# Will this change to a Trainium2 kernel pass its check?

The kernel runs 3 model parts in a row (bertb, ebf, cerebras) on the 8 cores of one Trainium2 chip. It is written with Tile and Bass and kept as a source tree under src/, which a build step joins into one file. The check builds it, runs it in the instruction-level simulator with the race detector on, and compares the outputs with a reference. The source before the change passes.

## The change

~~~diff
--- a/src/bertb/load.py
+++ b/src/bertb/load.py
@@ -10,8 +10,13 @@
 def projections(p):
     for name in ("k", "q", "v"):
         w, src = p.new("bertb.w" + name), p.ins["bertb_w_" + name][:, :].rearrange("(c k) n -> k c n", k=PARTS)
-        p.sp.dma_start(out=w[:, :, 0:64], in_=src[:, :, bass.ds(p.pid * 64, 64)])
-        p.sp.dma_start(out=w[:, :, 64:128], in_=src[:, :, bass.ds(p.pair * 64 + 512, 64)])
+        p.queue.dma_start(out=w[:, :, 0:64], in_=src[:, :, bass.ds(p.pid * 64, 64)])
+        p.queue.dma_start(out=w[:, :, 64:128], in_=src[:, :, bass.ds(p.pair * 64 + 512, 64)])
+def output_projection(p):
+    wo, src = p.new("bertb.wo"), p.ins["bertb_w_o"]
+    p.sp.dma_start(out=wo[0:64, :, :], in_=src[0:512, :].rearrange("(r d) n -> d r n", d=64))
+    for odd in range(2):
+        p.sp.dma_start(out=wo[64:128, odd::2, :], in_=src[512:768, :].rearrange("(r d) n -> d r n", d=64))
 def residuals(p):
     for part, lo in ((MAIN, SPLIT), (HEAD, 0)):
         p.sp.dma_start(out=p.new("bertb.x_" + part.name)[:], in_=p.ins["bertb_x"][bass.ds(p.pid * part.rows + lo, part.rows), :])
--- a/src/bertb/mix.py
+++ b/src/bertb/mix.py
@@ -5,12 +5,12 @@
     return exchange.Round(p, [p.new("bertb.mixT_" + part.name)[:] for part in (MAIN, HEAD)]).open()
 def send(p, r, part):
     r.all_to_all(p.get("bertb.stage_" + part.name)[:], "R p (S t) -> S p R t", t=part.rows)
-def project(p, bank, stream, part, wide):
+def project(p, bank, part, wide):
     name, n, mixT = part.name, part.rows, p.get("bertb.mixT_" + part.name)
     ps = wide.next([1024], parts=n)
     terms = [(p.get("ident")[:n, :n], p.get("bertb.x_" + name)[:]), bank.term(p, "b_o", n)]
-    wo = [stream.take(f"bertb.wo{i}") for i in range(2)]
-    rows(p, ps, terms + [(mixT[:, r, :], wo[r // 4][:, r % 4, :]) for r in range(8)], D)
+    wo = p.get("bertb.wo")
+    rows(p, ps, terms + [(mixT[:, r, :], wo[:, r, :]) for r in range(8)], D)
     return ps
 def normal(p, part, ps):
     norm.normal_rows(p, p.new("bertb.z_" + part.name), ps, part.rows)
--- a/src/bertb/plan.py
+++ b/src/bertb/plan.py
@@ -25,17 +25,9 @@
     for name in ("b_o", "b_down", "g_m", "b_m"):
         bank.add(name, "bertb_" + name, 0, D)
     return bank
-def wo_source(half):
-    def source(p):
-        src, r0 = p.ins["bertb_w_o"], 4 * half
-        out = [((slice(0, 64), slice(None), slice(None)), src[r0 * 64 : (r0 + 4) * 64, :].rearrange("(r d) n -> d r n", d=64))]
-        shared = src[512 + r0 * 32 : 512 + r0 * 32 + 128, :].rearrange("(r d) n -> d r n", d=64)
-        return out + [((slice(64, 128), slice(odd, 4, 2), slice(None)), shared) for odd in range(2)]
-    return source
 def loads():
-    out = [Load(f"bertb.wo{i}", [4, D], wo_source(i)) for i in range(2)]
-    out += [Load("bertb.up", [KC * FF], packed_source("bertb_w_up", 4), slots=4)]
-    return out + [Load(f"bertb.down{i}", [KC, D], rows_source("bertb_w_down", i * KC, KC)) for i in range(4)]
+    up = Load("bertb.up", [KC * FF], packed_source("bertb_w_up", 4), slots=4)
+    return [up] + [Load(f"bertb.down{i}", [KC, D], rows_source("bertb_w_down", i * KC, KC)) for i in range(4)]
 def bufs():
     b = []
     def add(key, free, first, last, dtype=BF16, **kw):
@@ -46,6 +38,7 @@
         add(name, [KC, 128], "b.load", "b.qkv")
     for name in ("qT", "kA", "kB"):
         add(name, [TOKENS], "b.load", "b.attn")
+    add("wo", [8, D], "b.load", "b.mix")
     add("qB", [TOKENS // 2], "b.qkv", "b.attn")
     add("v", [QT, 128], "b.qkv", "b.attn")
     add("p", [TOKENS], "b.attn", "b.attn", slots=3)
--- a/src/cerebras/attention.py
+++ b/src/cerebras/attention.py
@@ -5,17 +5,24 @@
 def emit(p, cols, ring):
     qT, kT, v, stage = (p.get("cerebras.qT"), p.get("cerebras.kT"), p.get("cerebras.v"), p.new("cerebras.stage"))
     causal, shared = p.get("cerebras.causal"), p.get("cerebras.causal_b")
-    units = [(qT[:, 0, t * PARTS : (t + 1) * PARTS], 0, causal[:, t, :], [(4 * t, None)]) for t in range(QT)]
-    units.append((p.get("cerebras.qB")[:], 1, shared[:], [(0, constants.EVEN), (4, constants.ODD)]))
-    for q, head, mask, places in units:
-        s, probs, pT, scratch, mix = (ring.next([TOKENS]), p.new("cerebras.p"), p.new("cerebras.pT"), p.new("cerebras.s"), p.new("cerebras.mix"))
-        p.pe.matmul(s[:], lhsT=q, rhs=kT[:, head, :], start=True, stop=True)
-        total = exp_rows_biased(p, probs[:], s[:], mask, scratch[:], PARTS, scratch[:])
-        transpose_probs(p, ring, probs, pT[:], PARTS, PARTS, range(QT), "dve")
-        o = ring.next([PARTS])
+    units = [(p.get("cerebras.qB")[:], 1, shared[:], [(0, constants.EVEN), (4, constants.ODD)])]
+    units += [(qT[:, 0, t * PARTS : (t + 1) * PARTS], 0, causal[:, t, :], [(4 * t, None)]) for t in range(QT)]
+    probs, totals, scores = ([], [], [])
+    for q, head, mask, _ in units:
+        scores.append(ring.next([TOKENS]))
+        p.pe.matmul(scores[-1][:], lhsT=q, rhs=kT[:, head, :], start=True, stop=True)
+    for (q, head, mask, _), s in zip(units, scores):
+        probs.append(p.new("cerebras.p"))
+        totals.append(exp_rows_biased(p, probs[-1][:], s[:], mask, PARTS))
+    outs = []
+    for (q, head, mask, _), x in zip(units, probs):
+        pT, o = p.new("cerebras.pT"), ring.next([PARTS])
+        transpose_probs(p, ring, x, pT[:], PARTS, PARTS, range(QT), "dve")
         weighted_rows(p, o[:], lambda i: pT[:, i, :], lambda i: v[:, i, head * 128 : (head + 1) * 128], QT)
+        outs.append(o)
+    for (q, head, mask, places), o, total in zip(units, outs, totals):
+        mix, oT = p.new("cerebras.mix"), ring.next([PARTS], BF16)
         p.dve.tensor_scalar(out=mix[:], in0=o[:], scalar1=inverse(p, total, PARTS), scalar2=None, op0=ALU.mult)
-        oT = ring.next([PARTS], BF16)
         p.pe.transpose(oT[:], mix[:], p.get("ident")[:])
         for at, keep in places:
             put(p, stage[:, at : at + 4, head, :], oT[:].rearrange("p (s t) -> p s t", t=OWN), cols.col(p, f"v{head}"), keep)
--- a/src/cerebras/plan.py
+++ b/src/cerebras/plan.py
@@ -65,7 +65,6 @@
         add(name, [2, TOKENS], "qkv", "attn")
     add("qB", [PARTS], "qkv", "attn")
     add("v", [QT, 256], "qkv", "attn")
-    add("s", [TOKENS], "attn", "attn", F32, slots=3)
     add("p", [TOKENS], "attn", "attn", slots=3)
     add("pT", [QT, PARTS], "attn", "attn", slots=3)
     add("mix", [PARTS], "attn", "attn", slots=3)
--- a/src/common/constants.py
+++ b/src/common/constants.py
@@ -28,7 +28,7 @@
     p.pool.memset(p.new("neg_half")[:], -0.5)
 def load_masks(p):
     table = p.nc.inline_tensor(mask_table(), name="core_masks")
-    p.sp.dma_start(out=p.new("masks")[:], in_=table[bass.ds(p.pid, 1), :, :].rearrange("a p c -> (a p) c"))
+    p.queue.dma_start(out=p.new("masks")[:], in_=table[bass.ds(p.pid, 1), :, :].rearrange("a p c -> (a p) c"))
 def mask(p, column, lo=0, hi=PARTS, n=1):
     return p.get("masks")[lo:hi, column : column + n]
 
--- a/src/common/program.py
+++ b/src/common/program.py
@@ -6,9 +6,9 @@
         self.flip = 0
     def stage(self, name):
         self.arena.now = name
-    def read_index(self):
-        self.pid = self.sp.partition_id()
-        self.pair = self.nc.s_assert_within(self.pid >> 1, 0, 3)
+    def read_index(self, engine):
+        pid = engine.partition_id()
+        self.pid, self.pair, self.queue = pid, self.nc.s_assert_within(pid >> 1, 0, 3), engine
     def evac_engine(self):
         self.flip ^= 1
         return "dve" if self.flip else "act"
--- a/src/common/softmax.py
+++ b/src/common/softmax.py
@@ -1,9 +1,9 @@
 from src.common.types import ALU, AF, BF16, F32, PARTS
-def exp_rows_biased(p, probs, scores, bias, scratch, rows, flat):
+def exp_rows_biased(p, probs, scores, bias, rows):
     top = p.small.tile([PARTS, 1], F32, name="top")
-    p.dve.tensor_tensor_reduce(out=scratch, in0=scores, in1=bias, op0=ALU.add, op1=ALU.min, scale=-1.0, scalar=1e30, accum_out=top[:rows, :])
+    p.dve.tensor_tensor_reduce(out=scores, in0=scores, in1=bias, op0=ALU.add, op1=ALU.min, scale=-1.0, scalar=1e30, accum_out=top[:rows, :])
     total = p.small.tile([PARTS, 1], F32, name="total")
-    p.act.activation(probs, flat, AF.Exp, bias=top[:rows, :], scale=-1.0, accum_out=total[:rows, :])
+    p.act.activation(probs, scores, AF.Exp, bias=top[:rows, :], scale=-1.0, accum_out=total[:rows, :])
     return total[:rows, :]
 def inverse(p, total, rows):
     inv = p.small.tile([PARTS, 1], F32, name="inv")
--- /dev/null
+++ b/src/common/warm.py
@@ -0,0 +1,5 @@
+def warm(p, n, bank):
+    ps, moving = p.arena.banks(bank, [512], name="warm"), p.get("ident")[:].unsqueeze(1).to_broadcast([128, 4, 128])
+    for _ in range(n):
+        p.pe.matmul(ps[:].rearrange("p (a b) -> p a b", a=4), lhsT=p.get("ident")[:], rhs=moving, start=True, stop=True)
+
--- a/src/ebf/attention.py
+++ b/src/ebf/attention.py
@@ -22,10 +22,10 @@
     c, pos = h // 2, stream.take(f"ebf.pos{h // 6}")
     q, k_all = p.get("ebf.qO" if h % 2 else "ebf.qE"), p.get("ebf.k_all")[:].rearrange("p r (c t) -> p r c t", t=OWN)
     halves = lambda x: x.rearrange("p (i t) -> p i t", i=2)
-    s, probs, scratch = ring.next([2, 512], parts=COLS), p.new("ebf.p"), p.new("ebf.s")
+    s, probs = ring.next([2, 512], parts=COLS), p.new("ebf.p")
     for i in range(2):
         p.pe.matmul(s[:, i, :HALF], lhsT=q[:, c, :], rhs=k_all[:, 4 * i : 4 * i + 4, c, :], start=True, stop=True)
-    total = exp_rows_biased(p, probs[:], s[:, :, :HALF], halves(pos[:, h % 6, :]), halves(scratch[:]), COLS, scratch[:])
+    total = exp_rows_biased(p, halves(probs[:]), s[:, :, :HALF], halves(pos[:, h % 6, :]), COLS)
     if h % 6 == 5:
         stream.done(f"ebf.pos{h // 6}")
     return probs, total
--- a/src/ebf/plan.py
+++ b/src/ebf/plan.py
@@ -22,8 +22,8 @@
 def loads():
     out = [Load("ebf." + key, [KC * D], packed_source("ebf_w_" + key[1])) for key in ("wk", "wv", "wq")]
     out += [Load(f"ebf.in{2 - i}", [KC, FF], packed_cols_source("ebf_w_in", (1 - i) * FF, FF), slots=2) for i in range(2)]
-    out += [Load(f"ebf.out{i}", [KC, D], rows_source("ebf_w_out", i * KC, KC)) for i in range(2)]
-    out += [Load(f"ebf.pos{i}", [HEADS // 2, TOKENS], position_source(i), parts=COLS) for i in range(2)]
+    pos = [Load(f"ebf.pos{i}", [HEADS // 2, TOKENS], position_source(i), parts=COLS) for i in range(2)]
+    out += pos[:1] + [Load(f"ebf.out{i}", [KC, D], rows_source("ebf_w_out", i * KC, KC)) for i in range(2)] + pos[1:]
     half = lambda i: Load(f"ebf.merge{i}", [KC, D], rows_source("ebf_w_merge", i * KC, KC))
     out += [half(1), Load("ebf.wo", [KC * D], packed_source("ebf_w_o")), half(0)]
     out += [Load("ebf.mup", [KC * FF], packed_source("ebf_w_mup", 2), slots=2)]
@@ -41,7 +41,7 @@
         return out + [(rows(HALO + OWN, COLS), view(0, HALO)[:, :, bass.ds(before, TOKENS)])]
     return source
 def taps():
-    cols = Columns("taps", "b.load", "b.qkv", "e.attn")
+    cols = Columns("taps", "b.load", "b.mix", "b.ffn")
     cols.add("taps", TAPS * FC, matrix("ebf_taps"))
     cols.add("merge_taps", MERGE_TAPS * FC, matrix("ebf_merge_taps"))
     return cols
@@ -49,19 +49,19 @@
     b = []
     def add(key, free, first, last, dtype=BF16, **kw):
         b.append(Buf("ebf." + key, free, dtype, first, last, **kw))
-    add("diag", [TAPS * FC, 128], "b.attn", "e.attn")
-    add("merge_diag", [MERGE_TAPS * FC, 128], "b.attn", "e.merge")
+    add("diag", [TAPS * FC, 128], "b.ffn", "e.attn")
+    add("merge_diag", [MERGE_TAPS * FC, 128], "b.ffn", "e.merge")
     add("z", [D], "e.front", "e.front", parts=OWN)
     add("ends", [2, KC, HALO], "e.front", "e.front")
-    add("edges", [8, 2 * KC * HALO], "b.ffn", "e.kv")
+    add("edges", [8, 2 * KC * HALO], "e.front", "e.kv")
     add("pick", [2, KC * HALO, 8], "e.kv", "e.kv", F32)
     add("halo", [2, KC * HALO], "e.kv", "e.kv", F32)
     add("hA", [KC, COLS], "e.front", "e.kv")
     add("hG", [KC, COLS], "e.front", "e.gate")
     add("k_own", [KC, OWN], "e.kv", "e.kv")
     add("v_own", [D], "e.kv", "e.kv", parts=OWN)
-    add("k_all", [8, KC * OWN], "b.ffn", "e.attn")
-    add("v_all", [8, D], "b.ffn", "e.attn", parts=OWN)
+    add("k_all", [8, KC * OWN], "e.front", "e.attn")
+    add("v_all", [8, D], "e.front", "e.attn", parts=OWN)
     add("qE", [KC, COLS], "b.attn", "e.attn")
     add("qO", [KC, COLS], "b.attn", "e.attn")
     add("gate", [FC, COLS], "e.gate", "e.attn")
@@ -70,7 +70,6 @@
     add("gated", [FC, NEAR], "e.attn", "e.attn")
     add("pair", [FC, NEAR], "e.attn", "e.merge")
     add("merged", [FC, OWN], "e.attn", "e.merge")
-    add("s", [TOKENS], "e.attn", "e.attn", F32, parts=COLS, slots=2)
     add("p", [TOKENS], "e.attn", "e.attn", parts=COLS, slots=2)
     add("pT", [8, COLS], "e.attn", "e.attn", parts=OWN, slots=2)
     add("mix", [D], "e.attn", "e.merge", parts=COLS)
--- a/src/schedule.py
+++ b/src/schedule.py
@@ -23,6 +23,8 @@
 from src.common.program import Program
 from src.common.stream import Stream
 from src.common.types import BF16
+from src.common.warm import warm
+from src.common.weave import Filler
 from src.common.weave import run as run_all
 from src.common.weave import weave
 from src.ebf import attention as ebf_attention
@@ -68,27 +70,28 @@
             cerebras(p, stream, cols[2], banks[2], narrow, spreads[1])
 def load(p, stream, cols, banks, taps):
     bertb_load.inputs(p)
-    p.read_index()
+    p.read_index(p.act)
     bertb_load.projections(p)
+    cols[0].load(p, p.act)
+    constants.load_masks(p)
     constants.emit(p)
     bertb_qkv.clear(p)
+    warm(p, 8, 5)
+    bertb_load.output_projection(p)
+    stream.start()
+    p.read_index(p.sp)
     taps.load(p, p.pool)
-    cols[0].load(p, p.sp)
-    constants.load_masks(p)
-    stream.start()
-    bertb_load.residuals(p)
     for b in banks:
         b.emit(p, p.pool)
     cols[1].load(p, p.pool)
     cols[2].load(p, p.sp)
+    bertb_load.residuals(p)
 def bertb(p, stream, cols, bank, taps, narrow, wide):
     p.stage("b.qkv")
     bertb_qkv.emit(p, cols[0], narrow)
-    taps.turn(p, 7)
     p.stage("b.attn")
     r, lanes = bertb_mix.open_round(p), Lanes(p, "bertb")
     ebf_front.clear_queries(p)
-    ebf_front.diagonals(p, taps, "ebf.diag", "taps", TAPS * FC, FC)
     for part in PARTS_HERE:
         p.new("bertb.mix_" + part.name)
         p.new("bertb.stage_" + part.name)
@@ -96,34 +99,36 @@
     bertb_mix.send(p, r, MAIN)
     bertb_mix.send(p, r, HEAD)
     r.close()
-    ebf_front.diagonals(p, taps, "ebf.merge_diag", "merge_taps", MERGE_TAPS * FC, FC)
     p.stage("b.mix")
     bertb_qkv.spread_norm_rows(p, bank, narrow)
-    cols[1].turn(p, 3)
-    cols[2].turn(p, 3)
-    bertb_mix.normal(p, MAIN, bertb_mix.project(p, bank, stream, MAIN, wide))
-    rows = bertb_mix.project(p, bank, stream, HEAD, wide)
-    stream.done("bertb.wo0", "bertb.wo1")
+    for c in (taps, cols[1], cols[2]):
+        c.turn(p, 3)
+    bertb_mix.normal(p, MAIN, bertb_mix.project(p, bank, MAIN, wide))
+    rows = bertb_mix.project(p, bank, HEAD, wide)
     bertb_mix.turn(p, cols[0], MAIN, narrow)
     bertb_mix.normal(p, HEAD, rows)
     p.stage("b.ffn")
+    ebf_front.diagonals(p, taps, "ebf.diag", "taps", TAPS * FC, FC)
     run_all(bertb_ffn.up(p, cols[0], stream, MAIN, narrow))
     bertb_mix.turn(p, cols[0], HEAD, narrow)
+    run_all(bertb_ffn.up(p, cols[0], stream, HEAD, narrow))
+    stream.done("bertb.up")
+    stream.hold()
     run_all(bertb_ffn.down_main(p, bank, stream, wide))
+    ebf_front.diagonals(p, taps, "ebf.merge_diag", "merge_taps", MERGE_TAPS * FC, FC)
 def ebf(p, stream, all_cols, banks, narrow, wide, spread):
     cols, bank = all_cols[1], banks[1]
+    p.stage("e.front")
     y0 = [bertb_out.tensor(p, part) for part in PARTS_HERE]
     r = ebf_kv.open_round(p, bertb_out.places(*y0))
     spread.emit(p, p.nc.inline_tensor(cerebras_tables.average(64), name="average64"))
-    p.stage("e.front")
     ebf_front.normal(p)
-    run_all(bertb_ffn.up(p, all_cols[0], stream, HEAD, narrow))
-    stream.done("bertb.up")
-    stream.hold()
+    head = Filler(bertb_ffn.down_head(p, banks[0], stream, narrow, spread))
+    head.some(22)
     ebf_front.own(p, r, cols, narrow)
     p.stage("e.kv")
     arrived = ebf_kv.emit(p, r, cols, bank, stream, wide, narrow)
-    run_all(bertb_ffn.down_head(p, banks[0], stream, narrow, spread))
+    head.rest()
     stream.done(*(f"bertb.down{i}" for i in range(4)))
     ebf_front.halo(p, cols)
     ebf_gate.queries(p, cols, stream, narrow)
@@ -140,7 +145,6 @@
     cerebras_tables.consts(p)
     ebf_merge.finish(p, cols, stream, BankRing(p.arena, [2, 3, 4, 5], "m"))
     bertb_out.store(p, *y0)
-    stream.hold()
     p.stage("e.mlp")
     ebf_mlp.emit(p, cols, bank, stream, wide, narrow)
 def cerebras(p, stream, cols, bank, narrow, spread):
@@ -148,17 +152,20 @@
     y1_rows = ebf_out.rows(p)
     r = cerebras_front.open_round(p, y1_rows)
     spread.emit(p, p.nc.inline_tensor(cerebras_tables.average(32), name="average32"))
-    stream.resume(cerebras_front.emit(p, r, narrow))
+    cerebras_front.emit(p, r, narrow)
+    warm(p, 20, 7)
     cerebras_front.spread(p, cols)
     p.stage("c.qkv")
+    cerebras_qkv.emit(p, cols, stream, narrow)
     ebf_out.send(p, r)
-    cerebras_qkv.emit(p, cols, stream, narrow)
     cerebras_front.residual(p, y1_rows)
     p.stage("c.attn")
     cerebras_attention.emit(p, cols, narrow)
     cerebras_mix.send(p, r)
+    warm(p, 16, 7)
     p.stage("c.mix")
     cerebras_mix.emit(p, r, cols, bank, stream, narrow, spread)
+    warm(p, 16, 7)
     p.stage("c.ffn")
     ebf_out.store(p, y1_rows)
     cerebras_ffn.emit(p, r, cols, stream, BankRing(p.arena, [0, 1], "f"))
~~~

## Review

The change moves loads between queues, drops scratch tiles, moves work between stages and adds a warm helper. What does src/schedule.py fix as order before the change, from the imports into the bertb stage?

~~~text
$ cat -n src/schedule.py | sed -n '20,99p'
20	from src.common.arena import Arena, BankRing, Buf
21	from src.common.blocked import Blocked
22	from src.common.lanes import Lanes
23	from src.common.program import Program
24	from src.common.stream import Stream
25	from src.common.types import BF16
26	from src.common.weave import run as run_all
27	from src.common.weave import weave
28	from src.ebf import attention as ebf_attention
29	from src.ebf import front as ebf_front
30	from src.ebf import gate as ebf_gate
31	from src.ebf import kv as ebf_kv
32	from src.ebf import merge as ebf_merge
33	from src.ebf import mlp as ebf_mlp
34	from src.ebf import out as ebf_out
35	from src.ebf import plan as ebf_plan
36	from src.ebf.config import FC, MERGE_TAPS, TAPS
37	STAGES = ["b.load", "b.qkv", "b.attn", "b.mix", "b.ffn", "e.front", "e.kv", "e.gate", "e.attn", "e.merge", "e.mlp"]
38	STAGES += ["c.front", "c.qkv", "c.attn", "c.mix", "c.ffn", "c.out"]
39	ENGINES = {getattr(mybir.EngineType, name) for name in ("PE", "Activation", "DVE", "Pool", "SP")}
40	def hand_over():
41	    return [
42	        Buf("y0.main", [768], BF16, "b.ffn", "e.merge", parts=96),
43	        Buf("y0.head", [384], BF16, "e.kv", "e.merge"),
44	        Buf("y1.own", [768], BF16, "e.mlp", "c.qkv", parts=96),
45	    ]
46	def all_loads():
47	    return bertb_plan.loads() + ebf_plan.loads() + cerebras_plan.loads()
48	def run(tc, ins, outs):
49	    cols = [bertb_plan.columns(), ebf_plan.columns(), cerebras_plan.columns()]
50	    banks = [bertb_plan.row_bank(), ebf_plan.row_bank(), cerebras_plan.row_bank()]
51	    bufs = constants.bufs(STAGES[0], STAGES[-1]) + Stream.bufs(STAGES[0], STAGES[-1]) + hand_over()
52	    bufs += bertb_plan.bufs() + ebf_plan.bufs() + cerebras_plan.bufs()
53	    taps = ebf_plan.taps()
54	    spreads = Blocked("average64", 64, 768, "b.ffn", "e.kv"), Blocked("average32", 32, 1536, "c.front", "c.ffn")
55	    for x in (*cols, *banks, taps, *spreads):
56	        bufs += x.bufs()
57	    arena = Arena(tc, STAGES, bufs)
58	    with tc.sbuf_pool(name="small", bufs=6) as small, tc.sbuf_pool(name="arena", bufs=1) as sbuf, tc.psum_pool(name="banks", bufs=1) as psum:
59	        arena.open(sbuf, psum)
60	        p = Program(tc, ins, outs, arena)
61	        p.small = small
62	        stream = Stream(p, all_loads())
63	        narrow, wide = BankRing(arena, [0, 1, 2, 3], "n"), BankRing(arena, [4, 6], "w")
64	        with tc.manual_schedule(engines=ENGINES):
65	            load(p, stream, cols, banks, taps)
66	            bertb(p, stream, cols, banks[0], taps, narrow, wide)
67	            ebf(p, stream, cols, banks, narrow, wide, spreads[0])
68	            cerebras(p, stream, cols[2], banks[2], narrow, spreads[1])
69	def load(p, stream, cols, banks, taps):
70	    bertb_load.inputs(p)
71	    p.read_index()
72	    bertb_load.projections(p)
73	    constants.emit(p)
74	    bertb_qkv.clear(p)
75	    taps.load(p, p.pool)
76	    cols[0].load(p, p.sp)
77	    constants.load_masks(p)
78	    stream.start()
79	    bertb_load.residuals(p)
80	    for b in banks:
81	        b.emit(p, p.pool)
82	    cols[1].load(p, p.pool)
83	    cols[2].load(p, p.sp)
84	def bertb(p, stream, cols, bank, taps, narrow, wide):
85	    p.stage("b.qkv")
86	    bertb_qkv.emit(p, cols[0], narrow)
87	    taps.turn(p, 7)
88	    p.stage("b.attn")
89	    r, lanes = bertb_mix.open_round(p), Lanes(p, "bertb")
90	    ebf_front.clear_queries(p)
91	    ebf_front.diagonals(p, taps, "ebf.diag", "taps", TAPS * FC, FC)
92	    for part in PARTS_HERE:
93	        p.new("bertb.mix_" + part.name)
94	        p.new("bertb.stage_" + part.name)
95	    bertb_attention.emit(p, cols[0], lanes, bertb_attention.units(MAIN) + bertb_attention.units(HEAD))
96	    bertb_mix.send(p, r, MAIN)
97	    bertb_mix.send(p, r, HEAD)
98	    r.close()
99	    ebf_front.diagonals(p, taps, "ebf.merge_diag", "merge_taps", MERGE_TAPS * FC, FC)
~~~

schedule.py lines 54 to 68 show one arena, one stream and narrow banks 0 to 3. A first hazard is the new cerebras attention holding three tiles at once; which shapes and bank counts does src/cerebras/attention.py have?

~~~text
$ cat -n src/cerebras/attention.py | sed -n '1,26p'
1	from src.cerebras.config import OWN, QT, TOKENS
2	from src.common import constants
3	from src.common.softmax import exp_rows_biased, inverse, transpose_probs, weighted_rows
4	from src.common.types import ALU, BF16, PARTS
5	def emit(p, cols, ring):
6	    qT, kT, v, stage = (p.get("cerebras.qT"), p.get("cerebras.kT"), p.get("cerebras.v"), p.new("cerebras.stage"))
7	    causal, shared = p.get("cerebras.causal"), p.get("cerebras.causal_b")
8	    units = [(qT[:, 0, t * PARTS : (t + 1) * PARTS], 0, causal[:, t, :], [(4 * t, None)]) for t in range(QT)]
9	    units.append((p.get("cerebras.qB")[:], 1, shared[:], [(0, constants.EVEN), (4, constants.ODD)]))
10	    for q, head, mask, places in units:
11	        s, probs, pT, scratch, mix = (ring.next([TOKENS]), p.new("cerebras.p"), p.new("cerebras.pT"), p.new("cerebras.s"), p.new("cerebras.mix"))
12	        p.pe.matmul(s[:], lhsT=q, rhs=kT[:, head, :], start=True, stop=True)
13	        total = exp_rows_biased(p, probs[:], s[:], mask, scratch[:], PARTS, scratch[:])
14	        transpose_probs(p, ring, probs, pT[:], PARTS, PARTS, range(QT), "dve")
15	        o = ring.next([PARTS])
16	        weighted_rows(p, o[:], lambda i: pT[:, i, :], lambda i: v[:, i, head * 128 : (head + 1) * 128], QT)
17	        p.dve.tensor_scalar(out=mix[:], in0=o[:], scalar1=inverse(p, total, PARTS), scalar2=None, op0=ALU.mult)
18	        oT = ring.next([PARTS], BF16)
19	        p.pe.transpose(oT[:], mix[:], p.get("ident")[:])
20	        for at, keep in places:
21	            put(p, stage[:, at : at + 4, head, :], oT[:].rearrange("p (s t) -> p s t", t=OWN), cols.col(p, f"v{head}"), keep)
22	def put(p, out, x, bias, keep):
23	    if keep is None:
24	        p.dve.tensor_scalar(out=out, in0=x, scalar1=bias, scalar2=None, op0=ALU.add)
25	    else:
26	        p.dve.tensor_scalar(out=out, in0=x, scalar1=bias, scalar2=constants.mask(p, keep), op0=ALU.add, op1=ALU.mult)
~~~

Cerebras attention takes scores, transposes and outputs from four narrow banks; it calls transpose_probs and weighted_rows. How many ring banks does transpose_probs take for each unit?

~~~text
$ cat -n src/common/softmax.py | sed -n '1,22p'
1	from src.common.types import ALU, AF, BF16, F32, PARTS
2	def exp_rows_biased(p, probs, scores, bias, scratch, rows, flat):
3	    top = p.small.tile([PARTS, 1], F32, name="top")
4	    p.dve.tensor_tensor_reduce(out=scratch, in0=scores, in1=bias, op0=ALU.add, op1=ALU.min, scale=-1.0, scalar=1e30, accum_out=top[:rows, :])
5	    total = p.small.tile([PARTS, 1], F32, name="total")
6	    p.act.activation(probs, flat, AF.Exp, bias=top[:rows, :], scale=-1.0, accum_out=total[:rows, :])
7	    return total[:rows, :]
8	def inverse(p, total, rows):
9	    inv = p.small.tile([PARTS, 1], F32, name="inv")
10	    p.dve.reciprocal(inv[:rows, :], total)
11	    return inv[:rows, :]
12	def transpose_probs(p, ring, probs, out, rows, parts, tiles, engine):
13	    ps = ring.next([len(tiles), rows], BF16, parts)
14	    for i, t in enumerate(tiles):
15	        p.pe.transpose(ps[:, i, :], probs[:rows, t * parts : (t + 1) * parts], p.get("ident")[:rows, :rows])
16	    if engine == "dve":
17	        p.dve.tensor_copy(out, ps[:])
18	    else:
19	        p.act.copy(out, ps[:])
20	def weighted_rows(p, out, probs_t, values, tiles):
21	    for i in range(tiles):
22	        p.pe.matmul(out, lhsT=probs_t(i), rhs=values(i), start=i == 0, stop=i == tiles - 1)
~~~

softmax.py line 13 takes one ring bank per transpose_probs, so in the changed cerebras loops the fourth-step reuse may put a later output on a live one. Does BankRing.next simply advance, and is nothing released by hand?

~~~text
$ cat -n src/common/arena.py | sed -n '70,82p'
70	    def banks(self, bank, free, dtype=F32, parts=PARTS, name="ps"):
71	        size = width(dtype)
72	        for n in free:
73	            size *= n
74	        assert bank * BANK + size <= 8 * BANK, (name, bank, free)
75	        return self.psum.tile([parts, *free], dtype, name=f"{name}_b{bank}", offset=bank * BANK)
76	class BankRing:
77	    def __init__(self, arena, banks, name):
78	        self.arena, self.list, self.name, self.n = arena, list(banks), name, 0
79	    def next(self, free, dtype=F32, parts=PARTS):
80	        bank = self.list[self.n % len(self.list)]
81	        self.n += 1
82	        return self.arena.banks(bank, free, dtype, parts, f"{self.name}{len(free)}")
~~~

BankRing.next takes a tile on the next bank of its list and releases nothing by hand; unit count in cerebras attention depends on QT. What are TOKENS, QT and OWN in src/cerebras/config.py?

~~~text
$ cat -n src/cerebras/config.py | sed -n '1,8p'
1	TOKENS, D, HEADS, HD, FF = 256, 1536, 12, 128, 6144
2	KC = D // 128
3	OWN, BLOCKS, SPAN = 32, 4, 384
4	FF_OWN = FF // 8
5	FC = FF_OWN // 128
6	QT = TOKENS // 128
7	SCALE = 0.088388348
8	MASKED = -1e30
~~~

The config gives TOKENS 256, hence QT 2 and three units; what a second tile at the offset of a live tile does is decided by Tile. Which files and lines of docs speak of release, offset, overlap or manual_schedule?

~~~text
$ grep -rnE 'manual_schedule|offset=|overlap|releas' docs
(library or docs, not printed)
~~~

The docs grep pointed to 02-tile.md lines 29 to 61, and to lines 184 and 194 on manual_schedule; line 184 keeps listed engines in written order. What does an overlapping offset tile wait for, according to the docs?

~~~text
$ cat -n docs/trainium-docs/programming-models/02-tile.md | sed -n '26,105p'
(library or docs, not printed)
~~~

02-tile.md line 48 says that the first write of a tile placed with offset= waits until tiles previously written there have been used for the last time, which makes the cerebras bank reuse a likely cycle. head.some(22) now runs part of down_head in e.front, while y0.head in schedule.py line 43 starts at e.kv. Where does src/bertb/ffn.py allocate its tiles and yield?

~~~text
$ cat -n src/bertb/ffn.py | sed -n '1,44p'
1	from src.bertb.config import D, FC, HEAD, KC, MAIN
2	from src.common import norm
3	from src.common.linear import evac, features, rows_pieces
4	from src.common.types import AF
5	def up(p, cols, stream, part, ring):
6	    name, n = part.name, part.rows
7	    hT, hid = p.get("bertb.hT_" + name), p.new("bertb.hid_" + name)
8	    w = stream.take("bertb.up")[:].rearrange("q (c n) -> q c n", c=KC)
9	    for m in range(FC):
10	        ps = ring.next([n])
11	        features(p, ps[:], lambda k: w[:, k, m * 128 : (m + 1) * 128], lambda k: hT[:, k, :], KC)
12	        evac(p, hid[:, m, :], ps[:], bias=cols.col(p, "b_up", m), func=AF.Gelu_apprx_tanh)
13	        yield
14	def down_main(p, bank, stream, wide):
15	    n, hT, hid = MAIN.rows, p.get("bertb.hT_main"), p.get("bertb.hid_main")
16	    ps, w = wide.next([1024], parts=n), [stream.take(f"bertb.down{i}") for i in range(4)]
17	    terms = [bank.term(p, "b_down", n)] + [(hid[:, k, :], w[k // KC][:, k % KC, :]) for k in range(FC)]
18	    yield from rows_pieces(p, ps, terms, D, residual(p, hT))
19	    mean, rstd = norm.row_stats(p, [ps[:, 0:384], ps[:, 384:768]], n)
20	    gain, bias = p.get("bertb.gain"), p.get("bertb.bias")
21	    norm.normalize_affine(p, p.new("y0.main")[:], ps[:, :D], mean, rstd, gain[:n, :], bias[:n, :], p.new("bertb.t_main")[:])
22	def residual(p, hT):
23	    for c in range(KC):
24	        first = -(-(512 - c) // KC)
25	        for lo, hi in ((0, first), (first, 128)):
26	            yield hT[:, c, :], p.get("ident")[:, lo:hi], slice(KC * lo + c, KC * (hi - 1) + c + 1, KC)
27	def down_head(p, bank, stream, ring, spread):
28	    n, hT, hid = HEAD.rows, p.get("bertb.hT_head"), p.get("bertb.hid_head")
29	    ps, w = ring.next([512]), [stream.take(f"bertb.down{i}") for i in range(4)]
30	    ones, row = bank.term(p, "b_down", n)
31	    terms = [(ones, lambda cols: row[:, cols])]
32	    terms += [(hid[:, k, :], lambda cols, k=k: w[k // KC][:, k % KC, cols]) for k in range(FC)]
33	    out = ps[:, : spread.span]
34	    pieces = spread.rows(p, out, terms)
35	    next(pieces)
36	    for c in range(KC):
37	        per = spread.span // KC
38	        for j in range(spread.blocks):
39	            tile = out[j * n : (j + 1) * n, c :: KC]
40	            p.pe.matmul(tile, lhsT=hT[:, c, :], rhs=p.get("ident")[:, j * per : (j + 1) * per], start=False, stop=False, skip_group_check=True, tile_position=(0, j * n))
41	    yield from pieces
42	    mean, rstd = norm.spread_stats(p, ring, out, p.get(spread.key)[:])
43	    gain, bias, t = p.get("bertb.gain_head"), p.get("bertb.bias_head"), p.new("bertb.t_head")
44	    norm.normalize_affine(p, p.new("y0.head")[:], out, mean, rstd, gain[:], bias[:], t[:])
~~~

The y0.head tile starts at e.kv, after the last yield of down_head. down_head holds one narrow bank across ebf_front.own, and ebf_kv.emit runs with narrow before head.rest. How many narrow banks does src/ebf/kv.py take?

~~~text
$ cat -n src/ebf/kv.py | sed -n '1,20p'
1	from src.common import exchange
2	from src.common.linear import evac, features, rows
3	from src.ebf.config import D, HALO, KC, OWN
4	def open_round(p, y0_places):
5	    return exchange.Round(p, [p.new("ebf." + key)[:] for key in ("edges", "k_all", "v_all")] + y0_places).open()
6	def emit(p, r, cols, bank, stream, wide, ring):
7	    hA = p.get("ebf.hA")
8	    wk, wv = (stream.take("ebf." + key)[:].rearrange("q (c n) -> q c n", c=KC) for key in ("wk", "wv"))
9	    k_own, v_own = p.new("ebf.k_own"), p.new("ebf.v_own")
10	    own = lambda k: hA[:, k, HALO : HALO + OWN]
11	    for m in range(KC):
12	        ps = ring.next([OWN])
13	        features(p, ps[:], lambda k: wk[:, k, m * 128 : (m + 1) * 128], own, KC)
14	        evac(p, k_own[:, m, :], ps[:], bias=cols.col(p, "b_k", m))
15	    r.gather(k_own[:].rearrange("p c t -> p (c t)"))
16	    ps = wide.next([1024], parts=OWN)
17	    rows(p, ps, [bank.term(p, "b_v", OWN)] + [(own(k), wv[:, k, :]) for k in range(KC)], D)
18	    stream.done("ebf.wk", "ebf.wv")
19	    evac(p, v_own[:], ps[:, :D])
20	    return r.gather(v_own[:])
~~~

kv.py line 12 takes KC narrow banks before head.rest; down_head yields from spread.rows, whose piece count decides whether head.some(22) ends before the bank is released. How many pieces and yields does src/common/blocked.py make?

~~~text
$ cat -n src/common/blocked.py | sed -n '1,19p'
1	from src.common.arena import Buf
2	from src.common.types import F32, PARTS
3	class Blocked:
4	    def __init__(self, key, own, width, first, last):
5	        self.key, self.own, self.blocks, self.span = key, own, PARTS // own, width * own // PARTS
6	        self.first, self.last = first, last
7	    def bufs(self):
8	        return [Buf(self.key, [PARTS], F32, self.first, self.last)]
9	    def emit(self, p, table):
10	        p.sp.dma_start(out=p.new(self.key)[:], in_=table[:, :])
11	    def cols(self, j):
12	        return slice(j * self.span, (j + 1) * self.span)
13	    def rows(self, p, out, terms):
14	        for i, (stationary, moving) in enumerate(terms):
15	            for j in range(self.blocks):
16	                at = slice(j * self.own, (j + 1) * self.own)
17	                tile = (stationary.base_partition(), j * self.own)
18	                p.pe.matmul(out[at, : self.span], lhsT=stationary, rhs=moving(self.cols(j)), start=i == 0, stop=i == len(terms) - 1, tile_position=tile)
19	            yield
~~~

blocked.py yields once per term and ffn.py line 35 takes the first, and kv.py line 12 takes KC banks before head.rest, so kv likely meets the live down_head bank. What is FC in the bertb config, which decides whether head.some(22) leaves terms over?

~~~text
$ grep -rnE = src/bertb/config.py
1:TOKENS, D, HEADS, HD, FF = 1280, 768, 12, 64, 3072
2:KC, FC = D // 128, FF // 128
3:SPLIT = 512
4:QT = TOKENS // 128
5:SCALE = 0.125
8:        self.name, self.tile, self.tiles, self.rows, self.at = name, tile, tiles, rows, at
9:        self.half = tiles // 2
10:        self.lo, self.hi = tile * 128, (tile + tiles) * 128
11:MAIN = Part("main", 4, 6, 96, 0)
12:HEAD = Part("head", 0, 4, 64, 3)
13:PARTS_HERE = (MAIN, HEAD)
~~~

FC is 24 in bertb; the kv loop in src/ebf/kv.py line 11 runs KC times. What is KC for ebf, and with it how far does kv turn the narrow ring?

~~~text
$ grep -rnE = src/ebf/config.py
1:TOKENS, D, HEADS, HD, FF = 768, 768, 12, 64, 1536
2:KC, FC = D // 128, FF // 128
3:OWN, HALO = 96, 4
4:COLS = OWN + 2 * HALO
5:NEAR = OWN + 2
6:SPAN = 2 * TOKENS - 1
7:SCALE = 0.125
8:TAPS, MERGE_TAPS = 7, 3
~~~

KC is 6 in ebf. Memory stays open, and stream takes after the dropped second hold also stay open. Does the changed kernel stop on the narrow PSUM banks?

## Verdict

1. The change splits bertb down_head with Filler: 22 pieces before ebf_front.own, the rest after ebf_kv.emit. It also splits cerebras attention into loops. narrow keeps banks 0 to 3 (schedule.py 63).
2. Before, down_head ran whole after kv, and each cerebras unit took four banks in turn (s, transposes, o, oT), finishing with each.
3. Tile's waits guard a bank, as before the change: the first write of a tile placed with offset= waits until every tile previously written there has been used for the last time (02-tile.md 48). The engines listed in manual_schedule issue in written order (line 184).
4. down_head has 1 + 24 terms; line 35 takes one, so 24 yields exceed 22 and its bank x stays live. kv takes KC, 6, more banks from the ring of four before head.rest, so it takes x again. That PE matmul waits for the last use of x, which needs matmuls of head.rest that PE issues later. This cycle weighs most.
5. Cerebras has QT 2, three units. From k: scores k to k+2, outputs k+3, k+5, k+7; the first oT, k+9, lies on the second output's bank k+5. PE's transpose waits for the second mix on DVE, which stands behind the first put, which waits for that transpose.
6. The stage limit of y0.head (e.kv) fits, since the head ends after kv. The indexed act loads precede read_index(p.sp). Open: memory, stream takes, later ring order.
7. The build likely stops in a deadlock.

Forecast: deadlock.

## The check

~~~text
tile_stack_bertb_ebf_cerebras.py: 44 modules, 1640 lines
E   concourse.bass_interp.DeadlockException: Deadlock detected!
E   Tile n1_b3_1836 (needed by I-1837, InstMatmult from src/common/linear.py:7) is waiting for a slot of tag 'offset=6144 bytes=2048 bufs=1 align_bytes=32' of pool 'banks' (bufs=1); all of that tag's slots are held by n1_b3_1738.
E   If the tiles on a line above must be live at the same time, raise bufs= for their tag or give some of them another tag.
E   If tiles on the same bytes must be live at the same time, give one of them other bytes, for example with offset= or a larger ring window.
Core 0 deadlocked waiting for tile slot n1_b3_1836 (space=PSUM, bytes=262144, tag=Some("offset=6144 bytes=2048 bufs=1 align_bytes=32_banks_101")) in I-1837
(cores stuck: [0]; every core's waits and its program are in check.log)
1 failed
~~~

## Finding the cause

The build stopped in a deadlock: the message names n1_b3_1836, written by linear.py line 7, waiting for bank 3 held by n1_b3_1738. Which waits does check.log give for these two tiles?

~~~text
$ grep -rnE '1738|1836|I-1837|ffn\.py|kv\.py' check.log
2:Core 0, ins I-1838, InstMatmult from src/common/linear.py:7 deadlocked waiting for instruction I-1837, InstMatmult from src/common/linear.py:7 to start in instruction I-1838
31:Core 0, ins I-1869, InstMatmult from src/common/linear.py:7 deadlocked waiting for instruction I-1837, InstMatmult from src/common/linear.py:7 to start in instruction I-1869
34:Core 0, ins I-1870, InstMatmult from src/common/linear.py:7 deadlocked waiting for instruction I-1837, InstMatmult from src/common/linear.py:7 to start in instruction I-1870
36:Core 0, ins I-1871, InstMatmult from src/common/linear.py:7 deadlocked waiting for instruction I-1837, InstMatmult from src/common/linear.py:7 to start in instruction I-1871
38:Core 0, ins I-1872, InstMatmult from src/common/linear.py:7 deadlocked waiting for instruction I-1837, InstMatmult from src/common/linear.py:7 to start in instruction I-1872
40:Core 0, ins I-1873, InstMatmult from src/common/linear.py:7 deadlocked waiting for instruction I-1837, InstMatmult from src/common/linear.py:7 to start in instruction I-1873
42:Core 0, ins I-1874, InstMatmult from src/common/linear.py:7 deadlocked waiting for instruction I-1837, InstMatmult from src/common/linear.py:7 to start in instruction I-1874
45:Core 0, ins I-1875, InstTensorScalarPtr from src/common/linear.py:27 deadlocked waiting for instruction I-1837, InstMatmult from src/common/linear.py:7 to start in instruction I-1875
5011:Core 0, ins I-3455, InstTensorScalarPtr from src/cerebras/qkv.py:21 deadlocked waiting for instruction I-3395, InstTensorScalarPtr from src/common/linear.py:23 to complete in instruction I-3455
5012:Core 0, ins I-3455, InstTensorScalarPtr from src/cerebras/qkv.py:21 deadlocked waiting for instruction I-3453, InstTensorCopy from src/common/linear.py:26 to start in instruction I-3455
5013:Core 0, ins I-3456, InstTensorScalarPtr from src/cerebras/qkv.py:22 deadlocked waiting for instruction I-3455, InstTensorScalarPtr from src/cerebras/qkv.py:21 to complete in instruction I-3456
5014:Core 0, ins I-3456, InstTensorScalarPtr from src/cerebras/qkv.py:22 deadlocked waiting for instruction I-3395, InstTensorScalarPtr from src/common/linear.py:23 to complete in instruction I-3456
5026:Core 0, ins I-3463, InstMatmult from src/cerebras/attention.py:13 deadlocked waiting for instruction I-3456, InstTensorScalarPtr from src/cerebras/qkv.py:22 to complete in instruction I-3463
5039:Core 0, ins I-3470, InstCustomDveAnt from src/common/softmax.py:4 deadlocked waiting for instruction I-3456, InstTensorScalarPtr from src/cerebras/qkv.py:22 to start in instruction I-3470
5852:Core 0, ins I-3683, InstActivation from src/common/linear.py:20 deadlocked waiting for instruction I-3455, InstTensorScalarPtr from src/cerebras/qkv.py:21 to start in instruction I-3683
6395:Core 0, ins I-3814, InstTensorTensor from src/cerebras/ffn.py:25 deadlocked waiting for instruction I-3809, InstMatmult from src/common/blocked.py:18 to complete in instruction I-3814
[cut]
~~~

What are the exact lines of ebf and cerebras in src/schedule.py now?

~~~text
$ cat -n src/schedule.py | sed -n '112,175p'
112	    run_all(bertb_ffn.up(p, cols[0], stream, MAIN, narrow))
113	    bertb_mix.turn(p, cols[0], HEAD, narrow)
114	    run_all(bertb_ffn.up(p, cols[0], stream, HEAD, narrow))
115	    stream.done("bertb.up")
116	    stream.hold()
117	    run_all(bertb_ffn.down_main(p, bank, stream, wide))
118	    ebf_front.diagonals(p, taps, "ebf.merge_diag", "merge_taps", MERGE_TAPS * FC, FC)
119	def ebf(p, stream, all_cols, banks, narrow, wide, spread):
120	    cols, bank = all_cols[1], banks[1]
121	    p.stage("e.front")
122	    y0 = [bertb_out.tensor(p, part) for part in PARTS_HERE]
123	    r = ebf_kv.open_round(p, bertb_out.places(*y0))
124	    spread.emit(p, p.nc.inline_tensor(cerebras_tables.average(64), name="average64"))
125	    ebf_front.normal(p)
126	    head = Filler(bertb_ffn.down_head(p, banks[0], stream, narrow, spread))
127	    head.some(22)
128	    ebf_front.own(p, r, cols, narrow)
129	    p.stage("e.kv")
130	    arrived = ebf_kv.emit(p, r, cols, bank, stream, wide, narrow)
131	    head.rest()
132	    stream.done(*(f"bertb.down{i}" for i in range(4)))
133	    ebf_front.halo(p, cols)
134	    ebf_gate.queries(p, cols, stream, narrow)
135	    p.stage("e.gate")
136	    ebf_gate.first(p, cols, bank, stream, wide, narrow)
137	    stream.resume(arrived)
138	    p.stage("e.attn")
139	    pair = BankRing(p.arena, [0, 1], "g")
140	    total = lambda: p.arena.banks(0, [1024], parts=96, name="x3")
141	    weave(ebf_attention.emit(p, stream), chain(ebf_gate.second(p, cols, stream, pair), ebf_merge.start(p, bank, stream, total)), 1.0)
142	    bertb_out.send(p, r)
143	    r.close()
144	    p.stage("e.merge")
145	    cerebras_tables.consts(p)
146	    ebf_merge.finish(p, cols, stream, BankRing(p.arena, [2, 3, 4, 5], "m"))
147	    bertb_out.store(p, *y0)
148	    p.stage("e.mlp")
149	    ebf_mlp.emit(p, cols, bank, stream, wide, narrow)
150	def cerebras(p, stream, cols, bank, narrow, spread):
151	    p.stage("c.front")
152	    y1_rows = ebf_out.rows(p)
153	    r = cerebras_front.open_round(p, y1_rows)
154	    spread.emit(p, p.nc.inline_tensor(cerebras_tables.average(32), name="average32"))
155	    cerebras_front.emit(p, r, narrow)
156	    warm(p, 20, 7)
157	    cerebras_front.spread(p, cols)
158	    p.stage("c.qkv")
159	    cerebras_qkv.emit(p, cols, stream, narrow)
160	    ebf_out.send(p, r)
161	    cerebras_front.residual(p, y1_rows)
162	    p.stage("c.attn")
163	    cerebras_attention.emit(p, cols, narrow)
164	    cerebras_mix.send(p, r)
165	    warm(p, 16, 7)
166	    p.stage("c.mix")
167	    cerebras_mix.emit(p, r, cols, bank, stream, narrow, spread)
168	    warm(p, 16, 7)
169	    p.stage("c.ffn")
170	    ebf_out.store(p, y1_rows)
171	    cerebras_ffn.emit(p, r, cols, stream, BankRing(p.arena, [0, 1], "f"))
172	    cerebras_ffn.total(p, bank, narrow, spread)
173	    p.stage("c.out")
174	    cerebras_out.emit(p, r)
175	    r.close()
~~~

down_head hands its ring on to norm.spread_stats. How many banks does spread_stats take while the output bank is live?

~~~text
$ cat -n src/common/norm.py | sed -n '1,39p'
1	from src.common.types import ALU, AF, EPS, F32, PARTS
2	def row_stats(p, pieces, rows):
3	    n = len(pieces)
4	    bn = p.small.tile([PARTS, n, 6], F32, name=f"bn{n}")
5	    for i, x in enumerate(pieces):
6	        p.dve.bn_stats(out=bn[:rows, i, :], in_=x)
7	    mv = p.small.tile([PARTS, 2], F32, name="mv")
8	    p.dve.bn_aggr(out=mv[:rows, :], in_=bn[:rows, :, :].rearrange("p a b -> p (a b)"))
9	    return mv[:rows, 0:1], inv_std(p, mv[:rows, 1:2], rows)
10	def spread_stats(p, ring, x, average):
11	    bn, mv, both = (p.small.tile([PARTS, n], F32, name=name) for n, name in ((6, "bn1"), (2, "mv1"), (2, "mv4")))
12	    p.dve.bn_stats(out=bn[:], in_=x)
13	    p.dve.bn_aggr(out=mv[:], in_=bn[:])
14	    p.dve.scalar_tensor_tensor(out=mv[:, 1:2], in0=mv[:, 0:1], scalar=mv[:, 0:1], in1=mv[:, 1:2], op0=ALU.mult, op1=ALU.add)
15	    ps = ring.next([2])
16	    p.pe.matmul(ps[:], lhsT=average, rhs=mv[:], start=True, stop=True)
17	    p.dve.tensor_copy(both[:], ps[:])
18	    square = p.small.tile([PARTS, 1], F32, name="square")
19	    p.dve.tensor_tensor(out=square[:], in0=both[:, 0:1], in1=both[:, 0:1], op=ALU.mult)
20	    p.dve.tensor_tensor(out=both[:, 1:2], in0=both[:, 1:2], in1=square[:], op=ALU.subtract)
21	    return both[:, 0:1], inv_std(p, both[:, 1:2], PARTS)
22	def inv_std(p, var, rows):
23	    t = p.small.tile([PARTS, 2], F32, name="rstd")
24	    p.dve.tensor_scalar(out=t[:rows, 0:1], in0=var, scalar1=EPS, scalar2=None, op0=ALU.add)
25	    p.pool.tensor_tensor(out=t[:rows, 1:2], in0=t[:rows, 0:1], in1=p.get("neg_half")[:rows, :], op=ALU.pow)
26	    return t[:rows, 1:2]
27	def normalize(p, out, x, mean, rstd):
28	    p.dve.tensor_scalar(out=out, in0=x, scalar1=mean, scalar2=rstd, op0=ALU.subtract, op1=ALU.mult)
29	def normalize_affine(p, out, x, mean, rstd, gain, bias, scratch):
30	    p.dve.scalar_tensor_tensor(out=scratch, in0=x, scalar=mean, in1=gain, op0=ALU.subtract, op1=ALU.mult)
31	    p.dve.scalar_tensor_tensor(out=out, in0=scratch, scalar=rstd, in1=bias, op0=ALU.mult, op1=ALU.add)
32	def affine(p, out, x, gain, bias, engine):
33	    if engine == "dve":
34	        p.dve.tensor_scalar(out=out, in0=x, scalar1=gain, scalar2=bias, op0=ALU.mult, op1=ALU.add)
35	    else:
36	        p.act.activation(out, x, AF.Identity, bias=bias, scale=gain)
37	def normal_rows(p, z, x, n):
38	    mean, rstd = row_stats(p, [x[:n, 0:384], x[:n, 384:768]], n)
39	    normalize(p, z[:n, :], x[:n, :768], mean, rstd)
~~~

A separate ring may share banks that are taken elsewhere. Where does src/ take banks by number, by wide, or from a BankRing?

~~~text
$ grep -rnE 'BankRing|wide\.next|arena\.banks|\.turn\(p, |warm\(p' src
src/ebf/kv.py:16:    ps = wide.next([1024], parts=OWN)
src/ebf/mlp.py:17:    ps = wide.next([1024], parts=OWN)
src/ebf/gate.py:18:        ps = wide.next([1024], parts=COLS)
src/ebf/attention.py:1:from src.common.arena import BankRing
src/ebf/attention.py:8:    rings = BankRing(p.arena, [2, 4], "es"), BankRing(p.arena, [6], "et"), BankRing(p.arena, [7], "eo")
src/schedule.py:20:from src.common.arena import Arena, BankRing, Buf
src/schedule.py:65:        narrow, wide = BankRing(arena, [0, 1, 2, 3], "n"), BankRing(arena, [4, 6], "w")
src/schedule.py:79:    warm(p, 8, 5)
src/schedule.py:105:        c.turn(p, 3)
src/schedule.py:108:    bertb_mix.turn(p, cols[0], MAIN, narrow)
src/schedule.py:113:    bertb_mix.turn(p, cols[0], HEAD, narrow)
src/schedule.py:139:    pair = BankRing(p.arena, [0, 1], "g")
src/schedule.py:140:    total = lambda: p.arena.banks(0, [1024], parts=96, name="x3")
src/schedule.py:146:    ebf_merge.finish(p, cols, stream, BankRing(p.arena, [2, 3, 4, 5], "m"))
src/schedule.py:156:    warm(p, 20, 7)
src/schedule.py:165:    warm(p, 16, 7)
src/schedule.py:168:    warm(p, 16, 7)
src/schedule.py:171:    cerebras_ffn.emit(p, r, cols, stream, BankRing(p.arena, [0, 1], "f"))
src/common/warm.py:1:def warm(p, n, bank):
src/common/warm.py:2:    ps, moving = p.arena.banks(bank, [512], name="warm"), p.get("ident")[:].unsqueeze(1).to_broadcast([128, 4, 128])
src/common/arena.py:76:class BankRing:
src/common/arena.py:82:        return self.arena.banks(bank, free, dtype, parts, f"{self.name}{len(free)}")
src/common/columns.py:43:            ps = p.arena.banks(bank, [PARTS], BF16, name="cols")
src/cerebras/ffn.py:14:        ps = p.arena.banks(2 + 3 * u, [D], name="part")
src/bertb/mix.py:10:    ps = wide.next([1024], parts=n)
src/bertb/attention.py:22:        self.sets = [p.arena.banks(3 * i, [1536], name="scores") for i in range(2)]
src/bertb/attention.py:23:        self.near = p.arena.banks(6, [NEAR, PARTS], BF16, name="near")
src/bertb/attention.py:24:        self.last = p.arena.banks(7, [8, PARTS], BF16, name="last")
src/bertb/ffn.py:16:    ps, w = wide.next([1024], parts=n), [stream.take(f"bertb.down{i}") for i in range(4)]
src/bertb/qkv.py:16:    cols.turn(p, 7)
~~~

check.log shows PE matmuls behind I-1837, and norm.py line 15 shows spread_stats taking one bank while the output lives; fixed banks elsewhere are listed. Cerebras attention also showed a second cycle in the lines read. Does the kernel pass when the held outputs get rings that do not wrap onto them?

The build stops because n1_b3_1836, first written by features at src/common/linear.py line 7, waits for bank 3 held by n1_b3_1738. The holder is likely the output of down_head (src/bertb/ffn.py line 29), now started by head.some(22) at src/schedule.py line 127 and kept until head.rest() at line 131. In between, ebf_front.own takes two narrow banks and ebf_kv.emit six, so the second kv tile is the fourth after own's start and meets the held bank. PE issues it before the matmuls of head.rest, behind which the last reads of that bank stand (ffn.py line 44, on DVE). The same wrap is open at line 163: cerebras attention takes three outputs from the ring of four banks before the first oT, and the first oT lands on the second output, whose reader stands on DVE behind the reader of that oT.

~~~diff
--- a/src/schedule.py
+++ b/src/schedule.py
@@ -123,11 +123,12 @@
     r = ebf_kv.open_round(p, bertb_out.places(*y0))
     spread.emit(p, p.nc.inline_tensor(cerebras_tables.average(64), name="average64"))
     ebf_front.normal(p)
-    head = Filler(bertb_ffn.down_head(p, banks[0], stream, narrow, spread))
+    head = Filler(bertb_ffn.down_head(p, banks[0], stream, BankRing(p.arena, [0, 1], "h"), spread))
+    beside = BankRing(p.arena, [1, 2, 3], "k")
     head.some(22)
-    ebf_front.own(p, r, cols, narrow)
+    ebf_front.own(p, r, cols, beside)
     p.stage("e.kv")
-    arrived = ebf_kv.emit(p, r, cols, bank, stream, wide, narrow)
+    arrived = ebf_kv.emit(p, r, cols, bank, stream, wide, beside)
     head.rest()
     stream.done(*(f"bertb.down{i}" for i in range(4)))
     ebf_front.halo(p, cols)
@@ -160,7 +161,7 @@
     ebf_out.send(p, r)
     cerebras_front.residual(p, y1_rows)
     p.stage("c.attn")
-    cerebras_attention.emit(p, cols, narrow)
+    cerebras_attention.emit(p, cols, BankRing(p.arena, [0, 1, 2, 3, 4, 5, 6], "a"))
     cerebras_mix.send(p, r)
     warm(p, 16, 7)
     p.stage("c.mix")
~~~

The build likely gets past both bank cycles: bank 0 stays with down_head while own and kv turn on banks 1 to 3, and cerebras attention on seven banks gives each oT a bank whose last reader stands earlier. The run then likely passes; memory already fitted at this build.

~~~text
tile_stack_bertb_ebf_cerebras.py: 44 modules, 1641 lines
Relative error of output 0 in the simulator: 3.565e-03
Relative error of output 1 in the simulator: 5.371e-03
Relative error of output 2 in the simulator: 5.911e-03
1 passed
~~~

The fix was run again with one part left out at a time (lines of the changed kernel):
- src/schedule.py:126: needed; without it: E   NameError: name 'beside' is not defined
- src/schedule.py:128: needed; without it: E   concourse.bass_interp.DeadlockException: Deadlock detected!
- src/schedule.py:130: needed; without it: E   concourse.bass_interp.DeadlockException: Deadlock detected!
- src/schedule.py:163: needed; without it: E   concourse.bass_interp.DeadlockException: Deadlock detected!

## Why

In src/schedule.py head.some(22) starts down_head and head.rest() ends it after ebf_kv.emit. Its output, likely n1_b3_1738, held bank 3 while ebf_front.own and the kv loop turned the narrow ring; n1_b3_1836 waited for that bank, ahead of the PE matmuls of head.rest() that the output's last use needs, and the build deadlocked. By the code, cerebras attention closes a second cycle: the first oT falls on the second output's bank, whose reader stands on DVE behind the first put, which needs that oT. With other rings at both places the check passed; restoring narrow at line 128, 130 or 163 alone deadlocked again. The lines printed from those reruns name no tiles, so the holders stay inferred.

In these runs a ring failed when it returned to a bank whose last use stood behind the waiting instruction, and held when those uses could finish first.

Read before the verdict: src/schedule.py:20-99, src/cerebras/attention.py:1-26, src/common/softmax.py:1-22, src/common/arena.py:70-82, src/cerebras/config.py:1-8, docs/trainium-docs/programming-models/02-tile.md:26-105, src/bertb/ffn.py:1-44, src/ebf/kv.py:1-20, src/common/blocked.py:1-19.
